# Will this change to a Trainium2 kernel pass its check?

The kernel runs 3 model parts in a row (unet, rnnt, qwen05) on the 8 cores of one Trainium2 chip. It is written with Tile and Bass and kept as a source tree under src/, which a build step joins into one file. The check builds it, runs it in the instruction-level simulator with the race detector on, and compares the outputs with a reference. The source before the change passes.

## The change

~~~diff
--- a/src/common/arena.py
+++ b/src/common/arena.py
@@ -20,6 +20,7 @@
     "unet work": (109, 145.5),
     "rnnt work": (109, 141.5),
     "rnnt vectors": (145.5, 151.5),
+    "unet out": (166.25, 167.5),
     "rnnt state": (165.5, 166.25),
     "rnnt out": (22.5, 27.5),
     "unet slots": (151.75, 161.75),
--- a/src/rnnt/layer.py
+++ b/src/rnnt/layer.py
@@ -10,8 +10,8 @@
     return first.ahead(k, p, cf.AHEAD)
 def prepare(k, p):
     first.prepare(k, p)
-def steps(k, p, y, yrows, during):
-    lstm.run(k, p, y, yrows)
+def steps(k, p, y, yrows, yout, during):
+    lstm.run(k, p, y, yrows, yout)
     during("steps")
 def mlp(k, p):
     parts = {}
--- a/src/rnnt/lstm.py
+++ b/src/rnnt/lstm.py
@@ -40,7 +40,7 @@
                 rhs = rhs.rearrange("p (n e s) -> p e n s", e=2, s=16)[:, parity]
             mm = add(k, out, p.w_in[:, t, m * 128 : m * 128 + 128], rhs)
     return mm
-def run(k, p, x, xrows):
+def run(k, p, x, xrows, copy):
     nc, v, a, psum = k.nc, k.nc.vector, k.nc.scalar, k.arena.over(*cf.BANKS)
     work = [*p.sig, *p.cand, *p.out, p.cell]
     dve = [*work, *p.fc, *p.ig, p.trail, p.xb, xrows, p.bias]
@@ -63,6 +63,8 @@
                             done.append(s.pe.up(last))
                 ready.append(done)
             states = []
+            if n == cf.STEPS - 1:
+                s.finished(s.dve, s.dve.up(v.tensor_copy(copy[:], xrows[:])), copy)
             for g, tiles in enumerate(cf.GROUPS):
                 count, ps = len(tiles), gates(k, g, n)
                 sig, cand, out, fc, ig = (x[g][:] for x in (p.sig, p.cand, p.out, p.fc, p.ig))
--- a/src/schedule.py
+++ b/src/schedule.py
@@ -19,25 +19,26 @@
     send = k.stream.send
     def in_unet(stage):
         if stage == "conv1":
-            send(unet_load.second(k, u) + rnnt_load.w_in(k, r, 0, 3) + qwen_load.vectors(k, q) + rnnt_load.first(k, r))
+            send(unet_load.second(k, u) + rnnt_load.w_in(k, r, 0, 3))
             qwen_tables.fixed(k, q)
         elif stage == "norm2":
             qwen_tables.vectors(k, q)
             qwen_tables.angles(k, q)
             rnnt_layer.prepare(k, r)
-        elif stage == "ahead":
-            send(rnnt_load.third(k, r))
         elif stage == "conv2":
             send(rnnt_load.w_in(k, r, 3, 5) + qwen_load.mixed(k, w[0], 0, 0))
         elif stage == "heads":
-            send(unet_load.fourth(k, u) + rnnt_load.second(k, r) + qwen_load.up(k, w[0], 0)[:1])
+            send(unet_load.fourth(k, u) + rnnt_load.second(k, r) + rnnt_load.third(k, r))
     def in_rnnt(stage):
         if stage == "steps":
+            unet_layer.send(k, u)
+            send(rnnt_load.fourth(k, r) + qwen_load.projections(k, w[0], 0))
             k.store(0, u.slots, range(6))
-            send(rnnt_load.fourth(k, r) + qwen_load.projections(k, w[0], 0) + qwen_load.mixed(k, w[0], 0, 1))
     def in_qwen(i, stage):
         if stage == "start":
             fill.run(k, k.arena.pairs[2], r.w_in, qwen_config.FILL)
+        elif i == 0 and stage == "project a":
+            send(qwen_load.up(k, w[0], 0)[:1] + qwen_load.mixed(k, w[0], 0, 1))
         elif i == 0 and stage == "project b":
             send(qwen_load.up(k, w[0], 0)[1:] + qwen_load.down(k, w[0], 0))
         elif i == 0 and stage == "up a":
@@ -50,12 +51,12 @@
         elif i == 1 and stage == "project b":
             send(qwen_load.down(k, w[1], 1))
     with tc.manual_schedule(), k.x.open(u.shared + q.shared):
-        send(unet_load.first(k, u))
+        send(unet_load.first(k, u) + qwen_load.vectors(k, q) + rnnt_load.first(k, r))
         k.stream.beside(unet_load.third(k, u))
         k.table("Silu")
         unet_layer.run(k, u, in_unet, lambda: (rnnt_layer.ahead(k, r), [r.w_back, r.state0, *k.arena.over(4)]))
         k.table("Sigmoid")
-        rnnt_layer.steps(k, r, u.y, u.yrows, in_rnnt)
+        rnnt_layer.steps(k, r, u.y, u.yrows, u.yout, in_rnnt)
         k.table("Exp")
         rnnt_layer.mlp(k, r)
         qwen_norm.first(k, q, r.yrows, r)
--- a/src/unet/layer.py
+++ b/src/unet/layer.py
@@ -17,8 +17,7 @@
     heads.run(k, p)
     during("heads")
     leave.residual(k, p)
-    gaps = ahead()
-    during("ahead")
-    leave.run(k, p, *gaps)
+    leave.run(k, p, *ahead())
+def send(k, p):
     leave.send(k, p)
 
--- a/src/unet/leave.py
+++ b/src/unet/leave.py
@@ -28,5 +28,5 @@
         s.dve.wait(s.pe, s.pe.up(turn.blocks(k, banks(1), [p.y[:, m, :] for m in range(5)], 128)))
         s.dve.up(nc.vector.tensor_copy(p.yrows[:], turn.view(banks(1), n, cf.C)))
 def send(k, p):
-    k.x.gather([(cf.ROWS, p.slots[:], p.yrows[:])], "R t c -> S t R c", hold=True)
+    k.x.gather([(cf.ROWS, p.slots[:], p.yout[:])], "R t c -> S t R c", hold=True)
 
--- a/src/unet/plan.py
+++ b/src/unet/plan.py
@@ -7,6 +7,7 @@
         self.wv, self.bv = put("u_wv", [128, 5, 192], BF16), put("u_bv", [128, 192], BF16)
         self.wo = put("u_wo", [128, 5, 640], BF16)
         self.y, self.yrows = put("u_y", [128, 5, 96], BF16), put("u_yrows", [96, 640], BF16)
+        self.yout = k.arena.region("unet out")("u_yout", [96, 640], BF16)
         put = k.arena.region("unet convs")
         self.w1, self.w2 = put("u_w1", [128, 3, 5, 80], BF16), put("u_w2", [128, 3, 5, 80], BF16)
         second = put("u_h1", [80, 768], BF16)
~~~

## Review

The diff adds the region "unet out" at (166.25, 167.5) to src/common/arena.py and places u_yout there. Which other regions of that file lie over 166.25 to 167.5, and how does region() turn these numbers into memory?

~~~text
$ cat -n src/common/arena.py | sed -n '1,75p'
1	from concourse import mybir
2	F32, BF16 = mybir.dt.float32, mybir.dt.bfloat16
3	BYTES = {F32: 4, BF16: 2}
4	BANK = 512
5	KB = 1024
6	SIZE = 207 * KB + 512
7	REGIONS = {
8	    "consts": (0, 1.75),
9	    "tables": (1.75, 12.5),
10	    "unet weights": (12.5, 27.5),
11	    "rnnt rows": (12.5, 15.25),
12	    "qwen first": (15.25, 22.5),
13	    "rnnt weights": (27.5, 109),
14	    "unet gathers": (54, 62),
15	    "unet convs": (62, 68.5),
16	    "qwen weights 1": (27.5, 70.5),
17	    "qwen half 0": (70.75, 97.75),
18	    "qwen shared": (97.75, 109),
19	    "qwen half 1": (109, 141.5),
20	    "unet work": (109, 145.5),
21	    "rnnt work": (109, 141.5),
22	    "rnnt vectors": (145.5, 151.5),
23	    "rnnt state": (165.5, 166.25),
24	    "rnnt out": (22.5, 27.5),
25	    "unet slots": (151.75, 161.75),
26	    "qwen weights 0": (162, 205),
27	    "zeros": (162, 164),
28	    "unet more": (164, 165.5),
29	    "angles": (205, 207.5),
30	    "qwen slots": (162, 190),
31	}
32	class Arena:
33	    def __init__(self, tc):
34	        self.nc = tc.nc
35	        self.slab = self.nc.alloc_sbuf_tensor("arena", [128, SIZE], mybir.dt.uint8)
36	        self.base = self.nc.sbuf_base - SIZE
37	        sizes = {0: 2, 2: 1, 3: 1, 4: 2, 6: 2}
38	        self.psum = {n: self.nc.alloc_psum_tensor(f"banks{n}", [128, count, BANK], F32) for n, count in sizes.items()}
39	        self.pairs = {n // 2: self.psum[n] for n in (0, 4, 6)}
40	    def banks(self, n):
41	        return self.psum[n][:, 0, :] if n in self.psum else self.psum[n - 1][:, 1, :]
42	    def over(self, *banks):
43	        return [t for n, t in self.psum.items() if not banks or {n, n + t.shape[1] - 1} & set(banks)]
44	    def region(self, name):
45	        return Region(self, *(int(kb * KB) for kb in REGIONS[name]))
46	class Region:
47	    def __init__(self, arena, at, end):
48	        self.arena, self.at, self.end = arena, at, end
49	    def __call__(self, name, shape, dtype):
50	        size = BYTES[dtype]
51	        for n in shape[1:]:
52	            size *= n
53	        at, self.at = self.at, self.at + -(-size // 32) * 32
54	        assert at % 32 == 0 and self.at <= self.end, (name, self.at / KB, self.end / KB)
55	        return self.arena.nc.alloc_sbuf_tensor_at(name, list(shape), dtype, offset=self.arena.base + at)
~~~

Lines 26 and 30 show "qwen weights 0" (162, 205) and "qwen slots" (162, 190) over the new region; the 1280 bytes of u_yout fill 166.25 to 167.5 exactly, and line 55 places them at fixed offsets. The diff sends qwen_load.up, mixed and projections into w[0]. Which tile of src/qwen05/plan.py, if that is where w[0] is placed, lies on these bytes?

~~~text
$ cat -n src/qwen05/plan.py | sed -n '1,60p'
1	from src.common.arena import BF16, F32
2	from src.qwen05 import config as cf
3	class Weights:
4	    def __init__(self, k, i):
5	        put = k.arena.region(f"qwen weights {i}")
6	        self.layer = i
7	        self.q, self.k, self.v = (put(f"q{i}_w{n}", [128, 7, 128], BF16) for n in "qkv")
8	        self.o = put(f"q{i}_wo", [128, 7, cf.C], BF16)
9	        self.gate, self.up = put(f"q{i}_wg", [128, 7, cf.HID], BF16), put(f"q{i}_wu", [128, 7, cf.HID], BF16)
10	        self.down = put(f"q{i}_wd", [128, 5, cf.C], BF16)
11	class Half:
12	    def __init__(self, k, put, first, shared, slots, g):
13	        self.g, self.tiles, self.lane = g, (2 * g, 2 * g + 1), cf.LANES * g
14	        name = lambda n: f"q{'ab'[g]}_{n}"
15	        [self.bank], at = k.arena.over(cf.X), 2 * cf.ROWS * g
16	        self.span, self.rows = slice(at, at + 2 * cf.ROWS), [slice(at + cf.ROWS * b, at + cf.ROWS * (b + 1)) for b in range(2)]
17	        self.both, self.x = k.arena.banks(cf.X)[self.span, 0 : cf.WIDE], [k.arena.banks(cf.X)[x, 0 : cf.WIDE] for x in self.rows]
18	        self.h, self.cols = put(name("h"), [cf.ROWS, cf.C], BF16), put(name("cols"), [128, cf.KT, cf.ROWS], BF16)
19	        self.sq, self.norm = put(name("sq"), [128, cf.WIDE], BF16), put(name("norm"), [128, 4], F32)
20	        self.ht = first(name("ht"), [128, 8, cf.KT, cf.ROWS], BF16)
21	        self.raw = [put(name(f"raw{i}"), [128, cf.HALF], BF16) for i in range(2)]
22	        self.t1 = [put(name(f"t1{i}"), [128, cf.HALF], BF16) for i in range(2)]
23	        self.t2 = [put(name(f"t2{i}"), [128, cf.HALF], BF16) for i in range(2)]
24	        self.q, self.k = put(name("q"), [128, cf.HALF], BF16), put(name("k"), [128, cf.HALF], BF16)
25	        self.vt, self.v = put(name("vt"), [128, cf.HALF], BF16), put(name("v"), [128, 2, 128], BF16)
26	        self.soft = put(name("soft"), [128, 4, 4], F32)
27	        self.mix = [put(name(f"mix{t}"), [128, 128], BF16) for t in range(2)]
28	        self.mixes, self.mixt = shared(name("mixes"), [cf.ROWS, 8, 128], BF16), put(name("mixt"), [128, 7, cf.ROWS], BF16)
29	        self.hid = put(name("hid"), [128, 5, cf.HALF], BF16)
30	        self.part = [put(name(f"part{t}"), [128, cf.C], BF16) for t in range(2)]
31	        self.parts = [shared(name(f"parts{t}"), [128, cf.C], BF16) for t in range(2)]
32	        self.slots = slots(name("slots"), [cf.ROWS, 8, cf.C], BF16)
33	        self.shared = [self.ht, self.mixes, *self.parts, self.slots]
34	class Plan:
35	    def __init__(self, k):
36	        put = k.arena.region("tables")
37	        self.mask, self.perm = put("q_mask", [128, 128], BF16), put("q_perm", [128, 128], BF16)
38	        self.same, self.fold = put("q_same", [128, 16], F32), put("q_fold", [128, 2, cf.ROWS], BF16)
39	        self.cos, self.sin = put("q_cos", [128, cf.T], BF16), put("q_sin", [128, cf.T], BF16)
40	        self.bv = put("q_bv", [128, 2, 128], BF16)
41	        self.rows, self.cols = put("q_rows", [4 + 4 * cf.KT, 128], BF16), put("q_cols", [128, 4 + 4 * cf.KT], F32)
42	        self.gains = self.cols[:, 4:].rearrange("p (n t) -> p n t", t=cf.KT)
43	        put = k.arena.region("angles")
44	        self.angles = [put(f"q_angle{i}", [128, 4, 32], BF16) for i in range(2)]
45	        self.angles4 = [put(f"q_angle4{i}", [128, 4, 4, 32], BF16) for i in range(2)]
46	        places = [k.arena.region(f"qwen half {g}") for g in range(2)]
47	        put = places[1]
48	        self.p = [put(f"q_p{i}", [128, 512], BF16) for i in range(4)]
49	        self.pt = [put(f"q_pt{i}", [128, 512], BF16) for i in range(2)]
50	        self.sg = [put(f"q_sg{i}", [128, cf.HALF], F32) for i in range(2)]
51	        others = [k.arena.region(f"qwen {name}") for name in ("first", "shared", "slots")]
52	        out = k.arena.region("rnnt out")
53	        self.halves = [Half(k, place, *others, g) for g, place in enumerate(places)]
54	        self.out1 = [out(f"q_out1{t}", [128, cf.FIRST], BF16) for t in range(4)]
55	        self.shared = [*self.out1, *(t for h in self.halves for t in h.shared)]
~~~

Lines 7 and 8 answer it: q, k and v take 7*128*2 = 1792 bytes each, so v lies at 165.5 to 167.25 and o begins at 167.25; u_yout (166.25 to 167.5) covers part of both. Hazards: o loaded at conv2 before the copy overwrites it; projections overwriting u_yout before the gather has read it; xrows, queue order and slots. Where are mixed, projections, up, vectors and the exchange's gather, open and hold defined?

~~~text
$ grep -rnE 'def (mixed|projections|up|vectors|gather|open|finished|store|send|beside|third|first|fourth|second|w_in|run)\b|hold|yrows|yout' src
src/qwen05/down.py:28:    def send(self):
src/qwen05/norm.py:39:    def send(self):
src/qwen05/norm.py:41:def send(k, h, hold=False):
src/qwen05/norm.py:42:    k.x.gather([(h.lane + cf.ROW, h.ht[:].rearrange("p r k s -> p r (k s)"), h.cols[:].rearrange("p k s -> p (k s)"))], "R p f -> S p R f", hold)
src/qwen05/norm.py:43:def first(k, p, rows, work):
src/qwen05/norm.py:68:        send(k, h, hold=h.g == 1)
src/qwen05/layer.py:11:def run(k, p, weights, during):
src/qwen05/tables.py:22:def vectors(k, p):
src/qwen05/fold.py:20:    def send(self):
src/qwen05/up.py:40:    def send(self):
src/qwen05/load.py:7:def projections(k, w, i):
src/qwen05/load.py:13:def mixed(k, w, i, j):
src/qwen05/load.py:16:def up(k, w, i):
src/qwen05/load.py:23:def vectors(k, p):
src/qwen05/heads.py:31:        def beside(s, step, late):
src/qwen05/heads.py:39:    def send(self):
src/schedule.py:15:def run(tc, ins, outs):
src/schedule.py:58:        rnnt_layer.steps(k, r, u.y, u.yrows, in_rnnt)
src/schedule.py:61:        qwen_norm.first(k, q, r.yrows, r)
src/common/stream.py:15:    def open(self, inst):
src/common/stream.py:18:    def send(self, groups):
src/common/stream.py:32:    def beside(self, loads):
src/common/order.py:5:    def up(self, inst):
src/common/order.py:20:    def finished(self, line, n, *tensors):
src/common/order.py:47:    def send(self):
src/common/fill.py:10:def run(k, pair, w, count):
src/common/exchange.py:8:    def open(self, outs):
src/common/exchange.py:17:    def gather(self, moves, pattern, hold=False):
src/common/exchange.py:18:        self.round(moves, hold, repeat=pattern)
src/common/exchange.py:21:    def round(self, moves, hold=False, **pattern):
src/common/exchange.py:31:            self.cc.wait_inc(self.cc.sems[RING + lane], count, acquire=dsts, block_collective=hold)
src/common/groupnorm.py:8:def run(k, s, parts, h, outs, t, gain, bias, func, bank, pending=None):
src/common/attend.py:14:def run(k, s, items, p, pt, soft, mask, scores, turns, outs, at, lag, by_act=lambda n: n % 3 != 1, beside=lambda s, step, late: None):
src/common/kernel.py:22:    def store(self, out, slots, blocks):
src/rnnt/down.py:5:    return dict(pe=[p.w_down, p.hid, pair], dve=[pair, p.xb, p.yrows])
src/rnnt/down.py:15:        s.dve.up(nc.vector.tensor_add(p.yrows[:, b * cf.HALF : (b + 1) * cf.HALF], outs[b], p.xb[:, b, :]))
src/rnnt/lstm.py:43:def run(k, p, x, xrows):
src/rnnt/layer.py:13:def steps(k, p, y, yrows, during):
src/rnnt/layer.py:14:    lstm.run(k, p, y, yrows)
src/rnnt/plan.py:15:        self.yrows = put("r_yrows", [64, 640], BF16)
(64 lines in all)
~~~

The list gives projections, mixed and up at src/qwen05/load.py lines 7, 13 and 16. Which ranges of wo does mixed(k, w[0], 0, 0), still sent at conv2, write, and which bytes do the projections write?

~~~text
$ cat -n src/qwen05/load.py | sed -n '1,40p'
1	from concourse import bass
2	from src.common.stream import Load, whole
3	from src.qwen05 import config as cf
4	TILES = "(k p) c -> p k c"
5	def heads(k):
6	    return k.pid % 7
7	def projections(k, w, i):
8	    ins, loads = k.group("qwen05_"), []
9	    for j in range(2):
10	        loads.append(Load(w.q, w.q[:, :, j * 64 : j * 64 + 64], ins["w_q"][i].rearrange(TILES, p=128)[:, :, bass.ds(heads(k) * 64 + 448 * j, 64)]))
11	    loads += [whole(w.k, ins["w_k"][i].rearrange(TILES, p=128)), whole(w.v, ins["w_v"][i].rearrange(TILES, p=128))]
12	    return [loads]
13	def mixed(k, w, i, j):
14	    rows = k.group("qwen05_")["w_o"][i].rearrange("(j r d) c -> j d r c", j=2, d=64)
15	    return [[Load(w.o, w.o[64 * j : 64 * j + 64, :, :], rows[j])]]
16	def up(k, w, i):
17	    ins = k.group("qwen05_")
18	    return [[whole(t, ins[n][i].rearrange(TILES, p=128))] for t, n in ((w.gate, "w_gate"), (w.up, "w_up"))]
19	def down(k, w, i):
20	    rows = k.group("qwen05_")["w_down"][i]
21	    first = Load(w.down, w.down[:, 0:4, :], rows[0:512, :].rearrange("(m p) c -> p m c", p=128))
22	    return [[first, Load(w.down, w.down[0:96, 4, :], rows[512:608, :])]]
23	def vectors(k, p):
24	    ins, loads = k.group("qwen05_"), []
25	    for i in range(2):
26	        for j in range(2):
27	            loads.append(Load(p.rows, p.rows[2 * i : 2 * i + 1, j * 64 : j * 64 + 64], ins["b_q"][i : i + 1, bass.ds(heads(k) * 64 + 448 * j, 64)]))
28	        loads.append(Load(p.rows, p.rows[2 * i + 1 : 2 * i + 2, :], ins["b_k"][i : i + 1, :]))
29	        loads.append(Load(p.bv, p.bv[:, i, :], ins["b_v"][i].partition_broadcast(128)))
30	    for n, (name, i) in enumerate((("g_a", 0), ("g_m", 0), ("g_a", 1), ("g_m", 1))):
31	        at = 4 + cf.KT * n
32	        loads.append(Load(p.rows, p.rows[at : at + cf.KT, :], ins[name][i].rearrange("(t p) -> t p", p=128)))
33	    return [loads + [whole(t, ins[n][:, :].rearrange("(i p) c -> p i c", p=128)) for t, n in zip(p.angles, ("cos", "sin"))]]
~~~

The list also points to gather and round of src/common/exchange.py at lines 17 to 31. What does a gather wait for, what does hold block, and what releases its source tile?

~~~text
$ cat -n src/common/exchange.py | sed -n '1,45p'
1	from contextlib import contextmanager
2	GROUPS = [list(range(8))]
3	RING, LANES = 3, 11
4	class Exchange:
5	    def __init__(self, k):
6	        self.k, self.rounds = k, []
7	    @contextmanager
8	    def open(self, outs):
9	        with self.k.tc.collective(replica_groups=GROUPS, shared_outs=[t[:] for t in outs], sems=RING + LANES) as self.cc:
10	            yield
11	            for i in range(max(0, len(self.rounds) - RING), len(self.rounds)):
12	                self.read(i)
13	    def read(self, i):
14	        sources = self.rounds[i]
15	        count = self.k.nc.gpsimd.remote_dma_broadcast_local_sem_inc * len(sources)
16	        self.cc.wait_inc(self.cc.sems[i % RING], count, acquire_for_writing=sources, block_collective=True)
17	    def gather(self, moves, pattern, hold=False):
18	        self.round(moves, hold, repeat=pattern)
19	    def scatter(self, moves, pattern):
20	        self.round(moves, rearrange=pattern)
21	    def round(self, moves, hold=False, **pattern):
22	        n, lanes = len(self.rounds), {}
23	        if n >= RING:
24	            self.read(n - RING)
25	        self.rounds.append([src for _, _, src in moves])
26	        for lane, dst, src in moves:
27	            sem, into = self.cc.sems[RING + lane], lanes.setdefault(lane, [0, []])
28	            into[0] += self.cc.remote_dma_broadcast_einops(dst, src, remote_sem=sem, local_sem=self.cc.sems[n % RING], **pattern)
29	            into[1].append(dst)
30	        for lane, (count, dsts) in lanes.items():
31	            self.cc.wait_inc(self.cc.sems[RING + lane], count, acquire=dsts, block_collective=hold)
~~~

In load.py line 15, mixed(…, 0) writes w.o[0:64, :, :], so partitions 0 to 63 at 167.25 to 167.5 are common with u_yout; line 11 loads all of v. In exchange.py a source is acquired for writing three rounds later (lines 16 and 24). When does stream.send issue a Load, and what does it wait for?

~~~text
$ cat -n src/common/stream.py | sed -n '1,60p'
1	from typing import NamedTuple
2	RING = 4
3	class Load(NamedTuple):
4	    tensor: object
5	    out: object
6	    source: object
7	def whole(tensor, source):
8	    return Load(tensor, tensor[:], source)
9	class Stream:
10	    def __init__(self, k):
11	        self.tc, self.queue = k.tc, k.nc.sync
12	        self.ring = [k.tc.alloc_semaphore(f"load{i}") for i in range(RING)]
13	        self.gate, self.opened, self.turn = k.tc.alloc_semaphore("gate"), 0, 0
14	        self.other, self.landed = k.nc.scalar, k.tc.alloc_semaphore("load_act")
15	    def open(self, inst):
16	        inst.then_inc(self.gate, 1)
17	        self.opened += 1
18	    def send(self, groups):
19	        done, counts = {}, {}
20	        with self.tc.tile_critical(done=done):
21	            if self.opened:
22	                self.queue.wait_ge(self.gate, self.opened)
23	            for group in groups:
24	                sem = self.ring[self.turn % RING]
25	                self.turn += 1
26	                if counts.get(sem):
27	                    self.queue.wait_ge(sem, counts[sem])
28	                for load in group:
29	                    self.queue.dma_start(out=load.out, in_=load.source).then_inc(sem, 16)
30	                counts[sem] = counts.get(sem, 0) + 16 * len(group)
31	                done[(sem, counts[sem])] = [t[:] for t in {load.tensor.name: load.tensor for load in group}.values()]
32	    def beside(self, loads):
33	        tensors = {load.tensor.name: load.tensor for load in loads}.values()
34	        with self.tc.tile_critical(done={(self.landed, 16 * len(loads)): [t[:] for t in tensors]}):
35	            for load in loads:
36	                self.other.dma_start(out=load.out, in_=load.source).then_inc(self.landed, 16)
~~~

The diff orders the new copy through s.finished, which the list places at src/common/order.py line 20. Which waits and releases does finished give u_yout, and does anything acquire its bytes before the copy?

~~~text
$ cat -n src/common/order.py | sed -n '1,60p'
1	from contextlib import contextmanager
2	class Line:
3	    def __init__(self, tc, engine, name):
4	        self.engine, self.sem, self.n = engine, tc.alloc_semaphore(name), 0
5	    def up(self, inst):
6	        inst.then_inc(self.sem, 1)
7	        self.n += 1
8	        return self.n
9	    def wait(self, other, n):
10	        if n > 0:
11	            self.engine.wait_ge(other.sem, n)
12	    def own(self):
13	        self.wait(self, self.n)
14	class Lines:
15	    def __init__(self, tc):
16	        nc = tc.nc
17	        self.pe, self.act, self.dve = Line(tc, nc.tensor, "pe"), Line(tc, nc.scalar, "act"), Line(tc, nc.vector, "dve")
18	        self.pool = Line(tc, nc.gpsimd, "pool")
19	        self.early = []
20	    def finished(self, line, n, *tensors):
21	        self.early.append((line, n, tensors))
22	@contextmanager
23	def section(k, **uses):
24	    done, lines = {}, k.lines
25	    lines.early = []
26	    for name in uses:
27	        getattr(lines, name).n = 0
28	    with k.tc.tile_critical(done=done):
29	        yield lines
30	        for line, n, tensors in [(getattr(lines, e), getattr(lines, e).n, t) for e, t in uses.items()] + lines.early:
31	            done.setdefault((line.sem, n), []).extend(t[:] for t in tensors)
32	def joined(k, *stages):
33	    uses = {}
34	    for stage in stages:
35	        for line, tensors in stage.uses().items():
36	            uses[line] = uses.get(line, []) + tensors
37	    with section(k, **uses) as s:
38	        for stage in stages:
39	            stage.emit(s)
40	    for stage in stages:
41	        stage.send()
42	class Stage:
43	    def __init__(self, k):
44	        self.k = k
45	    def uses(self):
46	        return {}
47	    def send(self):
48	        pass
49	class Table(Stage):
50	    def __init__(self, k, func):
51	        self.k, self.func = k, func
52	    def emit(self, s):
53	        self.k.table(self.func)
~~~

The diff inserts the copy at step cf.STEPS - 1 of lstm.run. Which tiles does the dve list at line 46 acquire, where does the copy stand on the vector engine, and does the line set s take in u_yout?

~~~text
$ cat -n src/rnnt/lstm.py | sed -n '43,105p'
43	def run(k, p, x, xrows):
44	    nc, v, a, psum = k.nc, k.nc.vector, k.nc.scalar, k.arena.over(*cf.BANKS)
45	    work = [*p.sig, *p.cand, *p.out, p.cell]
46	    dve = [*work, *p.fc, *p.ig, p.trail, p.xb, xrows, p.bias]
47	    with order.section(k, pe=[p.w_in, x, p.w_back, p.trail, *psum], act=[*work, *psum], dve=dve) as s:
48	        s.dve.up(v.tensor_add(p.xb[:].rearrange("t b c -> t (b c)"), xrows[0 : cf.ROWS, :], p.bias[:, 0, :]))
49	        ready = [[s.pe.up(drive(k, p, 0, x)), s.pe.up(drive(k, p, 1, x, 0))]]
50	        s.pe.up(drive(k, p, 1, x, 1))
51	        states = []
52	        for n in range(cf.STEPS):
53	            if n:
54	                state, done = (lambda t: p.trail[:, t, n * 16 - 16 : n * 16]), []
55	                for known, tiles in enumerate(cf.GROUPS):
56	                    s.pe.wait(s.dve, states[known])
57	                    for g in range(2):
58	                        for x, mm in enumerate(recur(k, p, g, n, tiles, state)):
59	                            last = mm()
60	                            if n == cf.STEPS - 1 and known == g == x == 0:
61	                                k.stream.open(last)
62	                        if known:
63	                            done.append(s.pe.up(last))
64	                ready.append(done)
65	            states = []
66	            for g, tiles in enumerate(cf.GROUPS):
67	                count, ps = len(tiles), gates(k, g, n)
68	                sig, cand, out, fc, ig = (x[g][:] for x in (p.sig, p.cand, p.out, p.fc, p.ig))
69	                cell, trail = (x[:, tiles[0] : tiles[-1] + 1, :] for x in (p.cell, p.trail))
70	                s.act.wait(s.pe, ready[n][g])
71	                sigmoids = s.act.up(a.activation(out=sig, in_=ps[:, 0 : 3 * count, :], func=ACTF.Sigmoid))
72	                tanh = s.act.up(a.activation(out=cand, in_=ps[:, 3 * count :, :], func=ACTF.Tanh))
73	                s.dve.wait(s.act, sigmoids)
74	                s.dve.up(v.tensor_mul(fc, sig[:, count : 2 * count, :], cell))
75	                s.dve.wait(s.act, tanh)
76	                s.dve.up(v.tensor_mul(ig, sig[:, 0:count, :], cand))
77	                s.dve.own()
78	                s.act.wait(s.dve, s.dve.up(v.tensor_add(cell, fc, ig)))
79	                s.dve.wait(s.act, s.act.up(a.activation(out=out, in_=cell, func=ACTF.Tanh)))
80	                states.append(s.dve.up(v.tensor_mul(trail[:, :, n * 16 : n * 16 + 16], sig[:, 2 * count :, :], out)))
~~~

The diff moves loads between stages of src/schedule.py. Which order of sends does the stream receive before and around the LSTM, and what are w[0] and the shared list?

~~~text
$ cat -n src/schedule.py | sed -n '1,70p'
1	from src.common import fill
2	from src.common.kernel import Kernel
3	from src.qwen05 import config as qwen_config
4	from src.qwen05 import layer as qwen_layer
5	from src.qwen05 import load as qwen_load
6	from src.qwen05 import norm as qwen_norm
7	from src.qwen05 import plan as qwen_plan
8	from src.qwen05 import tables as qwen_tables
9	from src.rnnt import layer as rnnt_layer
10	from src.rnnt import load as rnnt_load
11	from src.rnnt import plan as rnnt_plan
12	from src.unet import layer as unet_layer
13	from src.unet import load as unet_load
14	from src.unet import plan as unet_plan
15	def run(tc, ins, outs):
16	    k = Kernel(tc, ins, outs)
17	    u, r, q = unet_plan.Plan(k), rnnt_plan.Plan(k), qwen_plan.Plan(k)
18	    w = [qwen_plan.Weights(k, i) for i in range(2)]
19	    send = k.stream.send
20	    def in_unet(stage):
21	        if stage == "conv1":
22	            send(unet_load.second(k, u) + rnnt_load.w_in(k, r, 0, 3) + qwen_load.vectors(k, q) + rnnt_load.first(k, r))
23	            qwen_tables.fixed(k, q)
24	        elif stage == "norm2":
25	            qwen_tables.vectors(k, q)
26	            qwen_tables.angles(k, q)
27	            rnnt_layer.prepare(k, r)
28	        elif stage == "ahead":
29	            send(rnnt_load.third(k, r))
30	        elif stage == "conv2":
31	            send(rnnt_load.w_in(k, r, 3, 5) + qwen_load.mixed(k, w[0], 0, 0))
32	        elif stage == "heads":
33	            send(unet_load.fourth(k, u) + rnnt_load.second(k, r) + qwen_load.up(k, w[0], 0)[:1])
34	    def in_rnnt(stage):
35	        if stage == "steps":
36	            k.store(0, u.slots, range(6))
37	            send(rnnt_load.fourth(k, r) + qwen_load.projections(k, w[0], 0) + qwen_load.mixed(k, w[0], 0, 1))
38	    def in_qwen(i, stage):
39	        if stage == "start":
40	            fill.run(k, k.arena.pairs[2], r.w_in, qwen_config.FILL)
41	        elif i == 0 and stage == "project b":
42	            send(qwen_load.up(k, w[0], 0)[1:] + qwen_load.down(k, w[0], 0))
43	        elif i == 0 and stage == "up a":
44	            k.rows(1, q.out1)
45	            send(qwen_load.projections(k, w[1], 1) + qwen_load.mixed(k, w[1], 1, 0) + qwen_load.mixed(k, w[1], 1, 1))
46	        elif i == 0 and stage == "up b":
47	            send(qwen_load.up(k, w[1], 1)[:1])
48	        elif i == 1 and stage == "project a":
49	            send(qwen_load.up(k, w[1], 1)[1:])
50	        elif i == 1 and stage == "project b":
51	            send(qwen_load.down(k, w[1], 1))
52	    with tc.manual_schedule(), k.x.open(u.shared + q.shared):
53	        send(unet_load.first(k, u))
54	        k.stream.beside(unet_load.third(k, u))
55	        k.table("Silu")
56	        unet_layer.run(k, u, in_unet, lambda: (rnnt_layer.ahead(k, r), [r.w_back, r.state0, *k.arena.over(4)]))
57	        k.table("Sigmoid")
58	        rnnt_layer.steps(k, r, u.y, u.yrows, in_rnnt)
59	        k.table("Exp")
60	        rnnt_layer.mlp(k, r)
61	        qwen_norm.first(k, q, r.yrows, r)
62	        qwen_layer.run(k, q, w, in_qwen)
63	        for h in q.halves:
64	            k.store(2, h.slots, h.tiles)
~~~

Open: load.py line 15 fills w.o[0:64] at conv2 (schedule.py line 31, unchanged), and the copy at the last LSTM step then writes the first 256 bytes of w.o's partitions 0 to 95; exchange.py line 16 frees u_yout only at a later read, while the changed in_rnnt sends the projections, w.v among them, after the gather and rnnt_load.fourth. How do docs say overlapping bytes, acquire_for_writing and reads of overwritten tensors are treated?

~~~text
$ grep -rnE 'acquire_for_writing|overlap|another tensor|other tensor|different tensor|stale|overwritten|clobber' docs
(library or docs, not printed)
~~~

The result pointed to docs/trainium-docs/programming-models/02-tile.md, lines 154 to 170, where line 154 speaks of tensors placed by hand on shared bytes. What do the rules around those lines say of a read after an alias was written, and of the projections' load following a pending remote send of u_yout?

~~~text
$ cat -n docs/trainium-docs/programming-models/02-tile.md | sed -n '140,215p'
(library or docs, not printed)
~~~

The copy likely waits for the earlier load of w.o and then overwrites it. Still open is the load of w.v against the send that still reads u_yout. How does lib/concourse handle acquire_for_writing, and does its simulator refuse reads of bytes another tensor overwrote?

~~~text
$ grep -rnE 'acquire_for_writing|overlap.?kill|(now|since|been) (over)?written|belongs? to another|another tensor|owned by|uninitiali[sz]ed.*(read|SBUF)|[Rr]ead of (unwritten|stale|dead)|stale (read|tensor)' lib/concourse
(library or docs, not printed)
~~~

In lib/concourse/tile.py, lines 628 to 630 say that the issue-order token does not imply data readiness, and lines 742 to 744 that acquire_for_writing= takes, on a local_sem= slot, the buffers that this core's sends read, for which this core's later writes then wait. Lines 461 to 463 of bass_interp_rust.pyi describe a check, on by default, under which a read raises if it finds bytes unwritten or last written through another tensor. Both hazards on u_yout stay unclosed: the load of w.v during the send, and the overwritten part of w.o. Which of them does the check report?

## Verdict

1. The change copies u.yrows into u_yout during the last LSTM step and gathers from u_yout after that section, where the old gather read u_yrows.
2. arena.py places u_yout at 166.25 to 167.5. plan.py lines 7 and 8 put three 1.75 KB tiles from 162 on, so w.v covers 165.5 to 167.25 and w.o starts at 167.25. u_yout shares bytes with both.
3. Load against send: the changed in_rnnt sends the gather, then the projections, whose load.py line 11 writes all of w.v. The gather's source is released only by exchange.py line 16, which line 24 reaches three rounds later, or line 12 at the end. Both come after that load in program order. The hold at line 31 waits for arrivals on the lane and names only destinations. The stream's gate opens at the last step's matmul (lstm.py line 61), so it does not cover the send. Nothing read orders the remote read of u_yout before the write of w.v.
4. Copy against w.o: conv2 still loads w.o[0:64] before the copy. Tile likely orders the aliases, so the copy overwrites 256 bytes of each of those rows; no later load restores them. A later read of them would likely be a bad read.
5. Not opened in the looks: src/unet/load.py, kernel.store and the body of tile.py.
6. The load in step 3 comes earlier in the run than any likely read of w.o, so a data race weighs most.

Forecast: data race.

## The check

~~~text
tile_stack_unet_rnnt_qwen05.py: 47 modules, 1509 lines
E   concourse.bass_interp.WorkerRaceCondition: Worker process crashed during simulation: 1 (exit code 1), 2 (exit code 1), 3 (exit code 1), 4 (exit code 1), 5 (exit code 1), 6 (exit code 1), 7 (exit code 1), 8 (exit code 1)
E   Worker 1 raised bass_rust.RaceCondition: Single-core race (core 0)
E   WRITE(timed_kernel/q0_wv_282) without proper synchronization with prior op READ(timed_kernel/u_yout_117) that updates collective_2_88 to 96, but this WRITE only waited on collective_2_88 >= 0. The prior op reads the source of core 0's remote-DMA group 23: 1 of 8 directions arrived; core 0 semaphore 117: arrival value 34, this WRITE is ordered after 32 (semaphore values counted in increments since the start of the program). The current op is SDMA packets on HWDGE queue of SP (qSPDynamicHW) engines 0,1,2,3,4,5,6,7,8,9,10,11,12,13,14,15 (#71 on engine 0).
E   Prior Instruction I-1806 :  PL RemoteDMABroadcastHostgenTriggerAnt wait:S[dve]>=121 out=[dt.bfloat16@timed_kernel/u_slots_167_set:[[5120, 96], [1, 5120]]] in=[dt.bfloat16@timed_kernel/u_yout_117_set:[[640, 96], [1, 640]]] contiguous_bytes=1280 remote_sem=117 remote_sem_name=collective_6_88 local_sem_update=SyncUpdate(sync_type='semaphore', id=113, ant_name='collective_2_88', update_mode='sem-add-imm', update_value=16, update_reg=None) src_stride_d=0 src_stride_i=262144 src_stride_j=0 dst_stride_s=1280 dst_stride_i=262144 dst_stride_j=0 dim_i=96 dim_j=1 dst_shared=False cce=0 cce_dtype=0 replica_group_size=8 port_peer_only=False  layer=timed_kernel
E   Current Instruction I-1824 :  SP DMACopy wait:S[DMAHW0_88]>=16 out=[dt.bfloat16@timed_kernel/q0_wv_282_set:[[896, 128], [128, 7], [1, 128]]] in=[dt.bfloat16@qwen05_w_v_set:[[128, 128], [16384, 7], [1, 128]]] queue=qSPDynamicHW mode=Copy oob_is_err=True cce_op=AluOpType.bypass single_packet=False ant_dge_precooked=True  update:S[load2]+=16 layer=timed_kernel
E   Prior READ AP: PhysicalAccessPattern(ap=[[640, 96], [1, 640]], offset=0, dtype=dt.bfloat16, dynamic_ap_info=None, memref='timed_kernel/u_yout_117', memsetref='timed_kernel/u_yout_117_set', shape_register=None, bass_ap=None)
E   Current WRITE AP: PhysicalAccessPattern(ap=[[896, 128], [128, 7], [1, 128]], offset=0, dtype=dt.bfloat16, dynamic_ap_info=None, memref='timed_kernel/q0_wv_282', memsetref='timed_kernel/q0_wv_282_set', shape_register=None, bass_ap=None)
E   Shadow view of prior READ:1253
E   Shadow view of current WRITE:1302
E   Prior Instruction Traceback:
E     File "test_sim_stack_unet_rnnt_qwen05.py", line 1161, in test_tile_stack_unet_rnnt_qwen05
E       _rtest()
E     File "test_sim_stack_unet_rnnt_qwen05.py", line 867, in test_tile_stack_unet_rnnt_qwen05
E       _ret = tile_stack_unet_rnnt_qwen05_kernel(tc, ins, outs)
E     File "src/main.py:6, in tile_stack_unet_rnnt_qwen05_kernel
E       schedule__run(tc, ins, outs)
E     File "src/schedule.py:59, in schedule__run
E       rnnt_layer__steps(k, r, u.y, u.yrows, u.yout, in_rnnt)
E     File "src/rnnt/layer.py:15, in rnnt_layer__steps
E       during("steps")
E     File "src/schedule.py:34, in in_rnnt
E       unet_layer__send(k, u)
E     File "src/unet/layer.py:22, in unet_layer__send
E       unet_leave__send(k, p)
E     File "src/unet/leave.py:31, in unet_leave__send
E       k.x.gather([(unet_config__ROWS, p.slots[:], p.yout[:])], "R t c -> S t R c", hold=True)
E     File "src/common/exchange.py:18, in gather
E       self.round(moves, hold, repeat=pattern)
E     File "src/common/exchange.py:28, in round
E       into[0] += self.cc.remote_dma_broadcast_einops(dst, src, remote_sem=sem, local_sem=self.cc.sems[n % common_exchange__RING], **pattern)
E     File "concourse/tile.py", line 989, in remote_dma_broadcast_einops
E     File "concourse/bass.py", line 830, in remote_dma_broadcast_einops
E   Current Instruction Traceback:
E     File "test_sim_stack_unet_rnnt_qwen05.py", line 1161, in test_tile_stack_unet_rnnt_qwen05
E       _rtest()
E     File "test_sim_stack_unet_rnnt_qwen05.py", line 867, in test_tile_stack_unet_rnnt_qwen05
E       _ret = tile_stack_unet_rnnt_qwen05_kernel(tc, ins, outs)
E     File "src/main.py:6, in tile_stack_unet_rnnt_qwen05_kernel
...
E     File "src/common/stream.py:29, in send
E       self.queue.dma_start(out=load.out, in_=load.source).then_inc(sem, 16)
E   caused by RuntimeError: in instruction I-1824: OpDebugInfo(OpDebugInfoData { op_name: None, tensorizer_id: None, filename: Some("tile_stack_unet_rnnt_qwen05.py"), lineno: Some(197), bass_funcname: Some("common_stream__Stream.send"), kernel_name: Some("test_tile_stack_unet_rnnt_qwen05:timed_kernel"), 
E   (The other workers' errors are in this exception's `raised`, and on stderr.)
1 failed
~~~

## Finding the cause

The race is the one between the send of u_yout (I-1806) and the load of q0_wv (I-1824), as lines 11 of load.py and 16 of exchange.py suggested. In the region table 141.5 to 145.5 lies in "unet work" and in no rnnt or qwen region. Which tiles of src/unet/plan.py lie there?

~~~text
$ cat -n src/unet/plan.py | sed -n '1,60p'
1	from src.common.arena import BF16, F32
2	from src.unet import config as cf
3	class Plan:
4	    def __init__(self, k):
5	        put = k.arena.region("unet weights")
6	        self.wqk, self.wk2, self.wq2 = (put(f"u_w{n}", [128, 5, 128], BF16) for n in ("qk", "k2", "q2"))
7	        self.wv, self.bv = put("u_wv", [128, 5, 192], BF16), put("u_bv", [128, 192], BF16)
8	        self.wo = put("u_wo", [128, 5, 640], BF16)
9	        self.y, self.yrows = put("u_y", [128, 5, 96], BF16), put("u_yrows", [96, 640], BF16)
10	        self.yout = k.arena.region("unet out")("u_yout", [96, 640], BF16)
11	        put = k.arena.region("unet convs")
12	        self.w1, self.w2 = put("u_w1", [128, 3, 5, 80], BF16), put("u_w2", [128, 3, 5, 80], BF16)
13	        second = put("u_h1", [80, 768], BF16)
14	        put = k.arena.region("unet work")
15	        self.xs = put("u_xs", [128, 6, 80], BF16)
16	        self.rows = put("u_rows", [len(cf.GAINS), 80], BF16)
17	        self.qrows = put("u_qrows", [3, 128], BF16)
18	        self.cols, self.qcols = put("u_cols", [80, 10], F32), put("u_qcols", [128, 3], F32)
19	        self.bq8, self.pend = put("u_bq8", [128, 2], F32), put("u_pend", [80, 1], F32)
20	        self.stats, self.w = put("u_stats", [80, 2, 6], F32), put("u_w", [80, 8], F32)
21	        self.x = put("u_x", [80, 768], F32)
22	        self.h = [put("u_h0", [80, 768], BF16), second]
23	        gathers = (put, k.arena.region("unet gathers"))
24	        self.every = [[place(f"u_every{n}{t}", [128, 768], BF16) for t in range(5)] for n, place in enumerate(gathers)]
25	        self.res = put("u_res", [80, 8, 96], F32)
26	        self.mine = put("u_mine", [128, 5, 96], BF16)
27	        self.q, self.k = put("u_q", [64, 768], BF16), put("u_k", [64, 768], BF16)
28	        self.q2, self.k2, self.v = put("u_q2", [128, 96], BF16), put("u_k2", [128, 768], BF16), put("u_v", [128, 6, 192], BF16)
29	        self.p = [place(f"u_p{i}", [128, 768], BF16) for i, place in enumerate((put, put, k.arena.region("unet more")))]
30	        self.pt = [put(f"u_pt{i}", [128, 768], BF16) for i in range(2)]
31	        self.soft = put("u_soft", [128, 8, 4], F32)
32	        self.mix, self.last = [put(f"u_mix{t}", [128, 64], BF16) for t in range(6)], put("u_last", [96, 128], BF16)
33	        self.mixes, self.mixt = put("u_mixes", [96, 8, 64], BF16), put("u_mixt", [128, 5, 96], BF16)
34	        self.resid = put("u_resid", [128, 5, 96], F32)
35	        self.zeros = k.arena.region("zeros")("u_zeros", [128, 512], F32)
36	        k.nc.vector.memset(self.zeros[:], 0.0)
37	        self.slots = k.arena.region("unet slots")("u_slots", [96, 8, 640], BF16)
38	        self.resid_d = k.nc.dram_tensor("u_resid_d", [640, 96], F32)
39	        self.col = {n: self.cols[:, i : i + 1] for i, n in enumerate(cf.GAINS)}
40	        self.norm = [self.stats, self.w, self.cols]
41	        self.shared = [*self.every[0], *self.every[1], self.resid_d, self.mixes, self.slots]
~~~

In plan.py the work tiles run from 109 to 144.40625: xs through resid take 36256 bytes by the printed shapes (GAINS rows take 160), so u_resid at the end would share 160 bytes with a tile at 144.25 to 145.5. Does src/rnnt/plan.py leave room in "rnnt vectors" before 151.75, where no other region lies?

~~~text
$ cat -n src/rnnt/plan.py | sed -n '1,45p'
1	from src.common.arena import BF16, F32
2	from src.rnnt.config import GROUPS, VECTORS
3	COUNT = sum(n for _, n in VECTORS)
4	class Plan:
5	    def __init__(self, k):
6	        put = k.arena.region("rnnt weights")
7	        self.w_in, self.w_back = put("r_win", [128, 5, 2560], BF16), put("r_wback", [128, 5, 2560], BF16)
8	        self.w_o = put("r_wo", [128, 5, 640], BF16)
9	        self.w_up, self.w_down = put("r_wup", [128, 5, 1280], BF16), put("r_wdown", [128, 10, 640], BF16)
10	        put = k.arena.region("rnnt vectors")
11	        self.rows, self.cols = put("r_rows", [COUNT, 128], BF16), put("r_cols", [128, COUNT], F32)
12	        self.bias = put("r_bias", [64, 2, 640], BF16)
13	        self.hc = [put("r_h0", [16, 640], BF16), put("r_c0", [16, 640], BF16)]
14	        put = k.arena.region("rnnt rows")
15	        self.yrows = put("r_yrows", [64, 640], BF16)
16	        put = k.arena.region("rnnt work")
17	        state = k.arena.region("rnnt state")
18	        self.state0, self.cell, self.seed = state("r_state0", [128, 80], BF16), state("r_cell", [128, 5, 16], F32), state("r_seed", [128, 20], BF16)
19	        group = lambda name, n=1: [put(f"r_{name}{g}", [128, n * len(tiles), 16], F32) for g, tiles in enumerate(GROUPS)]
20	        self.sig, self.cand, self.out, self.fc, self.ig = group("sig", 3), group("cand"), group("out"), group("fc"), group("ig")
21	        self.trail = put("r_trail", [128, 5, 64], BF16)
22	        self.xb, self.x1 = put("r_xb", [64, 2, 320], F32), put("r_x1", [64, 2, 320], F32)
23	        self.stats, self.mv, self.w = put("r_stats", [64, 2, 6], F32), put("r_mv", [64, 2], F32), put("r_w", [64, 4], F32)
24	        self.hn, self.h = put("r_hn", [64, 640], BF16), put("r_h", [128, 5, 64], BF16)
25	        self.sq, self.scaled = put("r_sq", [64, 640], BF16), put("r_scaled", [64, 640], BF16)
26	        self.hid = put("r_hid", [128, 10, 64], BF16)
27	        at, self.col = 0, {}
28	        for name, n in VECTORS:
29	            self.col[name] = self.cols[:, at : at + n]
30	            at += n
~~~

The other candidate bytes are those of u_resid, which plan.py line 34 places last in "unet work". Who reads or writes p.resid in src/unet/leave.py, which the diff touches, and is that use over before the LSTM section begins?

~~~text
$ cat -n src/unet/leave.py | sed -n '1,35p'
1	from src.common import matmul
2	from src.common import order
3	from src.common import turn
4	from src.unet import config as cf
5	def residual(k, p):
6	    k.nc.sync.dma_start(out=p.resid[:], in_=p.resid_d[:, :].rearrange("(k p) t -> p k t", p=128))
7	def run(k, p, gaps, touched):
8	    nc, banks, psum = k.nc, k.arena.banks, k.arena.over(0, 2)
9	    pe, n = [p.mixes, p.last, p.mixt, p.wo, p.y, k.c.ident, *psum, *touched], cf.MINE
10	    third = -(-len(gaps) // 3)
11	    def fill(i):
12	        for mm in gaps[third * i : third * i + third]:
13	            mm()
14	    with order.section(k, pe=pe, dve=[p.mixt, p.resid, p.y, p.yrows, *psum]) as s:
15	        pairs_of_heads = [p.mixes[:, 2 * r : 2 * r + 2, :].rearrange("t r d -> t (r d)") for r in range(4)]
16	        s.dve.wait(s.pe, s.pe.up(turn.blocks(k, banks(0), [*pairs_of_heads, p.last[:]], n)))
17	        fill(0)
18	        s.pe.wait(s.dve, s.dve.up(nc.vector.tensor_copy(p.mixt[:].rearrange("p r t -> p (r t)"), turn.view(banks(0), 128, 5 * n))))
19	        for m in range(5):
20	            mm = matmul.accumulate(k, banks(2)[:, m * n : m * n + n], ((p.wo[:, r, m * 128 : m * 128 + 128], p.mixt[:, r, :]) for r in range(5)))
21	        s.dve.wait(s.pe, s.pe.up(mm))
22	        fill(1)
23	        flat = "p m t -> p (m t)"
24	        done = s.dve.up(nc.vector.tensor_add(p.y[:].rearrange(flat), banks(2)[:, 0 : 5 * n], p.resid[:].rearrange(flat)))
25	        s.finished(s.dve, done, p.y)
26	        s.pe.wait(s.dve, done)
27	        fill(2)
28	        s.dve.wait(s.pe, s.pe.up(turn.blocks(k, banks(1), [p.y[:, m, :] for m in range(5)], 128)))
29	        s.dve.up(nc.vector.tensor_copy(p.yrows[:], turn.view(banks(1), n, cf.C)))
30	def send(k, p):
31	    k.x.gather([(cf.ROWS, p.slots[:], p.yout[:])], "R t c -> S t R c", hold=True)
~~~

In leave.py, p.resid serves the DMA at line 6 and the tensor_add at line 24; in rnnt/plan.py, rows, cols, bias, h0 and c0 take 5536 of the 6144 bytes of "rnnt vectors", too little room. Moving that region up to 145.75 would leave 144.5 to 145.75 clear of u_resid's end at 144.40625. Which places take tiles from these regions?

~~~text
$ grep -rnE 'region\(|REGIONS|arena\.base|slab|alloc_sbuf' src
src/qwen05/plan.py:5:        put = k.arena.region(f"qwen weights {i}")
src/qwen05/plan.py:36:        put = k.arena.region("tables")
src/qwen05/plan.py:43:        put = k.arena.region("angles")
src/qwen05/plan.py:46:        places = [k.arena.region(f"qwen half {g}") for g in range(2)]
src/qwen05/plan.py:51:        others = [k.arena.region(f"qwen {name}") for name in ("first", "shared", "slots")]
src/qwen05/plan.py:52:        out = k.arena.region("rnnt out")
src/common/arena.py:7:REGIONS = {
src/common/arena.py:36:        self.slab = self.nc.alloc_sbuf_tensor("arena", [128, SIZE], mybir.dt.uint8)
src/common/arena.py:45:    def region(self, name):
src/common/arena.py:46:        return Region(self, *(int(kb * KB) for kb in REGIONS[name]))
src/common/arena.py:56:        return self.arena.nc.alloc_sbuf_tensor_at(name, list(shape), dtype, offset=self.arena.base + at)
src/common/consts.py:6:        put = k.arena.region("consts")
src/rnnt/plan.py:6:        put = k.arena.region("rnnt weights")
src/rnnt/plan.py:10:        put = k.arena.region("rnnt vectors")
src/rnnt/plan.py:14:        put = k.arena.region("rnnt rows")
src/rnnt/plan.py:16:        put = k.arena.region("rnnt work")
src/rnnt/plan.py:17:        state = k.arena.region("rnnt state")
src/unet/plan.py:5:        put = k.arena.region("unet weights")
src/unet/plan.py:10:        self.yout = k.arena.region("unet out")("u_yout", [96, 640], BF16)
src/unet/plan.py:11:        put = k.arena.region("unet convs")
src/unet/plan.py:14:        put = k.arena.region("unet work")
src/unet/plan.py:23:        gathers = (put, k.arena.region("unet gathers"))
src/unet/plan.py:29:        self.p = [place(f"u_p{i}", [128, 768], BF16) for i, place in enumerate((put, put, k.arena.region("unet more")))]
src/unet/plan.py:35:        self.zeros = k.arena.region("zeros")("u_zeros", [128, 512], F32)
src/unet/plan.py:37:        self.slots = k.arena.region("unet slots")("u_slots", [96, 8, 640], BF16)
~~~

The list shows "unet work" taken at src/unet/plan.py line 14 and "rnnt vectors" at src/rnnt/plan.py line 10, both by name, so moving them is contained in arena.py. The change also shifts loads of w.o[64:128] and w.gate to "project a". Does src/qwen05/layer.py raise that stage ahead of their readers for layer 0?

~~~text
$ cat -n src/qwen05/layer.py | sed -n '1,60p'
1	from src.common.order import Table, joined
2	from src.qwen05.down import Down
3	from src.qwen05.fold import Fold
4	from src.qwen05.heads import Heads
5	from src.qwen05.mixed import Mixed
6	from src.qwen05.norm import Norm
7	from src.qwen05.project import Project
8	from src.qwen05.up import Up
9	FIRST, LAST = slice(0, 3), slice(3, 5)
10	BANK = 2
11	def run(k, p, weights, during):
12	    a, b = p.halves
13	    during(0, "start")
14	    for i, w in enumerate(weights):
15	        if i == 0:
16	            joined(k, Project(k, p, a, w), Heads(k, p, a, w, behind=True))
17	            during(i, "project a")
18	        else:
19	            joined(k, Project(k, p, a, w))
20	            during(i, "project a")
21	            joined(k, Fold(k, p, b), Heads(k, p, a, w, Norm(k, p, b, 2, BANK)))
22	        joined(k, Project(k, p, b, w))
23	        during(i, "project b")
24	        joined(k, Mixed(k, a, w), Heads(k, p, b, w, Norm(k, p, a, 2 * i + 1, BANK)))
25	        k.table("Silu")
26	        joined(k, Up(k, p, a, w, FIRST))
27	        during(i, "up a")
28	        joined(k, Mixed(k, b, w), Up(k, p, a, w, LAST, Norm(k, p, b, 2 * i + 1, BANK)), Down(k, a, w))
29	        joined(k, Up(k, p, b, w, FIRST))
30	        during(i, "up b")
31	        joined(k, Fold(k, p, a, last=i == 1), Up(k, p, b, w, LAST, None if i else Norm(k, p, a, 2, BANK)), Table(k, "Exp"), Down(k, b, w))
32	    joined(k, Fold(k, p, b, last=True))
~~~

Line 17 of layer.py raises "project a" for layer 0 before Mixed(k, a, w) at line 24 and Up at line 26, the stages named like the load functions mixed and up, so the shifted loads stay in front of them. What remains is the placement of u_yout. Does the check pass once u_yout lies on bytes of no other region?

The message names the read of u_yout by the remote broadcast I-1806 and the write of q0_wv by the DMA I-1824. The diff's "unet out" line puts u_yout at 166.25 to 167.5 KB, where src/qwen05/plan.py lines 7 and 8 place w.v (165.5 to 167.25) and the start of w.o. The changed in_rnnt sends the gather and then the projections. The source is released by exchange.py line 16, reached three rounds later through line 24 or at the close, and the message says that the write only waited on collective_2_88 >= 0, the send's local semaphore. The copy also overwrites 256 bytes of each of the w.o rows that mixed(k, w[0], 0, 0) sends at conv2. Tiles of "unet work" end at 144.40625 KB, so 144.5 to 145.75 becomes free once "rnnt vectors" moves up by 0.25 KB.

~~~diff
--- a/src/common/arena.py
+++ b/src/common/arena.py
@@ -17,10 +17,10 @@
     "qwen half 0": (70.75, 97.75),
     "qwen shared": (97.75, 109),
     "qwen half 1": (109, 141.5),
-    "unet work": (109, 145.5),
+    "unet work": (109, 144.5),
     "rnnt work": (109, 141.5),
-    "rnnt vectors": (145.5, 151.5),
-    "unet out": (166.25, 167.5),
+    "rnnt vectors": (145.75, 151.75),
+    "unet out": (144.5, 145.75),
     "rnnt state": (165.5, 166.25),
     "rnnt out": (22.5, 27.5),
     "unet slots": (151.75, 161.75),
~~~

The check likely passes: u_yout then shares bytes with no tile of another region, so the projections' load no longer meets the pending send and w.o keeps its first rows. The assert in Region would stop the build if the tiles of "unet work" passed 144.5 KB.

~~~text
tile_stack_unet_rnnt_qwen05.py: 47 modules, 1509 lines
Relative error of output 0 in the simulator: 2.671e-03
Relative error of output 1 in the simulator: 3.643e-03
Relative error of output 2 in the simulator: 4.241e-03
1 passed
~~~

The fix was run again with one part left out at a time (lines of the changed kernel):
- src/common/arena.py:20: not needed, the check passes without it.
- src/common/arena.py:22: needed, the last part left.

What is left of the fix, which passes:

~~~diff
--- a/src/common/arena.py
+++ b/src/common/arena.py
@@ -19,8 +19,8 @@
     "qwen half 1": (109, 141.5),
     "unet work": (109, 145.5),
     "rnnt work": (109, 141.5),
-    "rnnt vectors": (145.5, 151.5),
-    "unet out": (166.25, 167.5),
+    "rnnt vectors": (145.75, 151.75),
+    "unet out": (144.5, 145.75),
     "rnnt state": (165.5, 166.25),
     "rnnt out": (22.5, 27.5),
     "unet slots": (151.75, 161.75),
~~~

## Why

The diff placed u_yout at 166.25 to 167.5 KB in src/common/arena.py, over parts of w.v and w.o of layer 0 (src/qwen05/plan.py). The changed in_rnnt sends the gather from u_yout and then the projections, whose load writes w.v. The source's release, line 16 of src/common/exchange.py, comes three rounds later or at the close, after that load in program order. RaceCondition names this pair: the write of q0_wv only waited on collective_2_88 >= 0, while the read of u_yout updates it to 96. With u_yout at 144.5 to 145.75 and "rnnt vectors" 0.25 KB higher, the check passed. That move also ended the overlap with w.o, whose effect the runs do not isolate. In these runs, the projections' load raced where it shared bytes with the gather's pending source, and held where it shared none.

Read before the verdict: src/common/arena.py:1-75, src/qwen05/plan.py:1-60, src/qwen05/load.py:1-40, src/common/exchange.py:1-45, src/common/stream.py:1-60, src/common/order.py:1-60, src/rnnt/lstm.py:43-105, src/schedule.py:1-70, docs/trainium-docs/programming-models/02-tile.md:140-215.
